# Will this change to a Trainium2 kernel pass its check?

The kernel runs 3 model parts in a row (w2v, aftf, olmo1) on the 8 cores of one Trainium2 chip. It is written with Tile and Bass and kept as a source tree under src/, which a build step joins into one file. The check builds it, runs it in the instruction-level simulator with the race detector on, and compares the outputs with a reference. The source before the change passes.

## The change

~~~diff
--- a/src/schedule.py
+++ b/src/schedule.py
@@ -35,35 +35,37 @@
         w2v_enter.rows_first(K)
         gather(K, "h0_1", "h0_s")
         both = attend.Attend(K, (w2v.A, w2v.B))
-        attend.steps(K, both, 12, qkv.Rest(K, load.project(K) + load.kept(K) + load.after(K) + load.up(K)), head=lambda s: w2v_enter.tiles(K, s))
+        rest = qkv.Rest(K, load.project(K) + load.kept(K) + load.after(K) + load.up(K))
+        attend.steps(K, both, 12, rest, head=lambda s: w2v_enter.tiles(K, s))
         scatter(K, "mixA_d", "mixA_s")
-        attend.steps(K, both, 5, kept=attend.FLIPS)
+        attend.steps(K, both, 5, rest, kept=attend.FLIPS)
         project.matmuls(K, A, aftf_load.rows(K) + olmo1_load.gate_up(K, "up00"))
         project.statistics(K, A)
         project.norm(K, A)
         project.columns(K, A)
         gather(K, "hA_d", "hA_s")
         project.bias(K, A)
-        attend.steps(K, both, 9)
-        scatter(K, "mixB_d", "mixB_s")
+        attend.steps(K, both, 7)
         tables.load(K, ACTF.Gelu_apprx_tanh)
         mlp.run(K, A, range(4), loads=load.down(K) + olmo1_load.vectors(K) + aftf_load.positions(K) + olmo1_load.gate_up(K, "up01"))
         mlp.run(K, A, downs=range(4))
         scatter(K, "pA_d0", "pA_s0")
         mlp.run(K, A, downs=range(4, 8))
         pA = scatter(K, "pA_d1", "pA_s1", later=True)
-        project.matmuls(K, B)
-        project.statistics(K, B)
+        attend.steps(K, both, 4)
         aftf_load.columns(K)
         pA()
+        scatter(K, "mixB_d", "mixB_s")
     with exchange.round_of(K, 5, "x1_d", "hB_d", "mix2_d", "h2_d0", "h2_d1"):
         finish.run(K, A, ("stg2", 0), aftf_load.early(K) + aftf_load.after(K))
         enter.run(K, a["yA"])
         project.columns(K, aftf_groups.ENTER)
         x1 = gather(K, "x1_d", "x1_s", later=True)
+        project.matmuls(K, B)
+        near.weigh(K)
+        project.statistics(K, B)
         project.norm(K, B)
         project.columns(K, B)
-        near.weigh(K)
         near.flip(K)
         olmo1_load.cast(K)
         x1()
--- a/src/w2v/attend.py
+++ b/src/w2v/attend.py
@@ -12,7 +12,7 @@
         yield q - g.spans[b][0], q // 256, q % 256 // 32, (stop - q) // 32
         q = stop
 FLIPS = (4, 6)
-BREAK = 2
+BREAK = 4
 class Attend:
     def __init__(self, K, groups):
         self.K, self.s, self.i = K, None, 0
--- a/src/w2v/enter.py
+++ b/src/w2v/enter.py
@@ -42,10 +42,13 @@
         s.last(s.pe, a["rows0"], a["rows1"], a["ones"], a["ident"], a["xe1"], a["h0_0"], a["wk1"], a["xt0"], a["xt1"], a.pair[2])
         s.last(s.pool, st, a["power"])
         s.free(normal[-1], a["xt0"], a["xt1"], a["xt2"], a["xt3"])
+        s.free(sums, a["sq"], a["xt3"], a["xt4"])
+        for mark in done[0]:
+            s.free(mark, a["h0_0"], a.pair[0])
         for e in (s.act, s.dve):
-            s.last(e, a["h0_0"], a["vec0"], st, a.pair[0], a.pair[3])
+            s.last(e, a["vec0"], st, a.pair[3])
         s.last(s.dve, a["vec1"])
-        s.last(s.act, a["sq"], a["xt3"], a["xt4"], a.pair[2])
+        s.last(s.act, a.pair[2])
 def tiles(K, s):
     nc, a, st = K.nc, K.A, K.A["st1"]
     third = norms.rstd(s, nc, st[:, 4:5, :], EPS, a["power"][:, 0:1], norms.moments(s, nc, st[:, 4, :], D))
--- a/src/w2v/plan.py
+++ b/src/w2v/plan.py
@@ -27,7 +27,7 @@
     "xA": (102 * KB, (64, 1024), F32, 0, 8),
     "xB": (106 * KB, (96, 1024), F32, 0, 13),
     "xAb": (110 * KB, (64, 1024), BF16, 0, 5),
-    "xBb": (112 * KB, (96, 1024), BF16, 0, 7),
+    "xBb": (195 * KB, (96, 1024), BF16, 0, 9),
     "mixA_s": (114 * KB, (128, 8, 64), BF16, 2, 4),
     "mixA_d": (115 * KB, (128, 8, 64), BF16, 0, 4),
     "mixB_s": (116 * KB, (128, 8, 96), BF16, 3, 7),
@@ -52,7 +52,7 @@
     "bd1": (68 * KB, (96, 1024), BF16, 0, 13),
     "st1": (62 * KB + 512, (128, 6, 16), F32, 0, 1),
     "stg1": (197 * KB + 768, (128, 2, 16), F32, 4, 13),
-    "att1": (63 * KB, (128, 22, 4), F32, 2, 6),
+    "att1": (63 * KB, (128, 24, 4), F32, 2, 6),
     "zg": (64 * KB, (96, 1024), BF16, 4, 7),
 }
 
--- a/src/w2v/qkv.py
+++ b/src/w2v/qkv.py
@@ -38,28 +38,24 @@
 def parity(cols, odd):
     return cols.rearrange("p (i two) -> p i two", two=2)[:, :, odd]
 class Rest:
-    CHUNKS = {2: (1, 1), 3: (1, 1), 4: (1, 1), 5: (2, 1), 6: (1, 1), 7: (1, 0), 8: (1, 1), 9: (1, 1), 10: (1, 0), 11: (1, 0)}
+    CHUNKS = {2: (1, 1), 3: (1, 1), 4: (1, 1), 5: (2, 1), 6: (1, 1), 7: (1, 0), 12: (3, 0), 13: (0, 1), 14: (0, 1), 15: (0, 1)}
     WARM = {0: 3, 1: 3, 2: 1}
-    NEEDS = (5, 10, 11)
+    NEEDS = (5, 11, 12)
     def __init__(self, K, loads):
         self.K, self.h0, self.h1, self.marks, self.loads = K, K.A["h0_0"], K.A["h0_1"], [], loads
         self.free = {5: [], 7: []}
         self.pieces = self.all()
     def go(self, s, i, place):
         K, self.s = self.K, s
-        if not place and i in self.NEEDS:
-            s.pe.wait(*self.marks)
         n = self.CHUNKS.get(i, (0, 0))[place]
         for _ in range(n):
             next(self.pieces)
-        if n:
-            s.last(s.pe, self.h0, self.h1, *(K.A[f"w{n}1"] for n in "qkv"))
-            for e in (s.act, s.dve):
-                s.last(e, K.A.pair[2], K.A.pair[3])
+        if not place and i in self.NEEDS:
+            s.pe.wait(*self.marks)
         if place and i in self.WARM:
             warm.matmuls(K, K.A.bank(5), self.WARM[i])
             s.last(s.pe, K.A["ident"], K.A.pair[2])
-    def project(self, bank, cols, w, tokens, by, last=True):
+    def project(self, bank, cols, w, tokens, by, block=1):
         ps = self.K.A.bank(bank)[:, cols]
         self.s.pe.wait(*self.free[bank])
         for k in range(8):
@@ -67,8 +63,10 @@
             if k < 7 and k % by == by - 1:
                 yield
         self.full = self.s.pe.tick(step)
+        self.s.last(self.s.pe, self.K.A[w], self.K.A[f"h0_{block}"])
     def ready(self, bank, mark):
         self.free[bank] = [mark]
+        self.s.last(mark[0], self.K.A.pair[bank // 2])
         self.marks.append(mark)
     def all(self):
         K, h0, h1 = self.K, self.h0, self.h1
@@ -98,7 +96,7 @@
         s.last(s.act, vT)
         self.ready(7, valued(K, s, s.act, 5, 5, ps, s.pe.tick(step)))
         yield
-        yield from self.project(7, slice(0, 320), "wq1", lambda k: parity(h0[:, k, :], 0), 3)
+        yield from self.project(7, slice(0, 320), "wq1", lambda k: parity(h0[:, k, :], 0), 3, block=0)
         self.ready(7, queries(K, self.s, "B", 0, 320, seven[:, 0:320], self.full))
         yield
         yield from self.project(7, slice(0, 192), "wq1", lambda k: self.some(k, 0), 8)
~~~

## Review

No result has been shown yet. The change moves attention steps, the memory of xBb, the timing of the rest of the projections and several frees. What order of phases and rounds does src/schedule.py set before the change?

~~~text
$ cat -n src/schedule.py | sed -n '1,80p'
1	from src.aftf import enter, mix, near
2	from src.aftf import groups as aftf_groups
3	from src.aftf import load as aftf_load
4	from src.aftf import plan as aftf_plan
5	from src.common import arena, consts, exchange, finish, mlp, project, stores, tables, warm
6	from src.common.context import Kernel
7	from src.common.types import ACTF
8	from src.olmo1 import down, gateup
9	from src.olmo1 import enter as olmo1_enter
10	from src.olmo1 import fold as olmo1_fold
11	from src.olmo1 import load as olmo1_load
12	from src.olmo1 import plan as olmo1_plan
13	from src.w2v import attend, load, qkv
14	from src.w2v import enter as w2v_enter
15	from src.w2v import config as w2v
16	from src.w2v import plan as w2v_plan
17	from src.w2v.groups import GROUP
18	PLAN = {**consts.PLAN, **w2v_plan.PLAN, **aftf_plan.PLAN, **olmo1_plan.PLAN}
19	def run(tc, ins, outs):
20	    nc = tc.nc
21	    with nc.sbuf_tensor("arena", [128, arena.SIZE // 4], arena.F32) as slab:
22	        K = Kernel(tc, ins, outs, arena.Arena(nc, slab, PLAN))
23	        with tc.manual_schedule():
24	            stages(K)
25	def stages(K):
26	    a, load_ = K.A, K.stream.issue
27	    A, B, (C, D), P = GROUP["A"], GROUP["B"], aftf_groups.STRIPES, aftf_groups.PROJECT
28	    load_(K, "first", load.first(K))
29	    load.entered(K)
30	    consts.make(K)
31	    qkv.zeros(K)
32	    load_(K, "late_rows", load.late_rows(K))
33	    K.read_rank()
34	    with exchange.round_of(K, 6, "h0_1", "mixA_d", "mixB_d", "hA_d", "pA_d0", "pA_d1"):
35	        w2v_enter.rows_first(K)
36	        gather(K, "h0_1", "h0_s")
37	        both = attend.Attend(K, (w2v.A, w2v.B))
38	        attend.steps(K, both, 12, qkv.Rest(K, load.project(K) + load.kept(K) + load.after(K) + load.up(K)), head=lambda s: w2v_enter.tiles(K, s))
39	        scatter(K, "mixA_d", "mixA_s")
40	        attend.steps(K, both, 5, kept=attend.FLIPS)
41	        project.matmuls(K, A, aftf_load.rows(K) + olmo1_load.gate_up(K, "up00"))
42	        project.statistics(K, A)
43	        project.norm(K, A)
44	        project.columns(K, A)
45	        gather(K, "hA_d", "hA_s")
46	        project.bias(K, A)
47	        attend.steps(K, both, 9)
48	        scatter(K, "mixB_d", "mixB_s")
49	        tables.load(K, ACTF.Gelu_apprx_tanh)
50	        mlp.run(K, A, range(4), loads=load.down(K) + olmo1_load.vectors(K) + aftf_load.positions(K) + olmo1_load.gate_up(K, "up01"))
51	        mlp.run(K, A, downs=range(4))
52	        scatter(K, "pA_d0", "pA_s0")
53	        mlp.run(K, A, downs=range(4, 8))
54	        pA = scatter(K, "pA_d1", "pA_s1", later=True)
55	        project.matmuls(K, B)
56	        project.statistics(K, B)
57	        aftf_load.columns(K)
58	        pA()
59	    with exchange.round_of(K, 5, "x1_d", "hB_d", "mix2_d", "h2_d0", "h2_d1"):
60	        finish.run(K, A, ("stg2", 0), aftf_load.early(K) + aftf_load.after(K))
61	        enter.run(K, a["yA"])
62	        project.columns(K, aftf_groups.ENTER)
63	        x1 = gather(K, "x1_d", "x1_s", later=True)
64	        project.norm(K, B)
65	        project.columns(K, B)
66	        near.weigh(K)
67	        near.flip(K)
68	        olmo1_load.cast(K)
69	        x1()
70	        gather(K, "hB_d", "hB_s")
71	        project.bias(K, B)
72	        warm.run(K, 5)
73	        mix.run(K, aftf_load.late(K) + olmo1_load.gate_up(K, "gate00"))
74	        scatter(K, "mix2_d", "mix2_s")
75	        fold = olmo1_fold.Fold(K, 0)
76	        olmo1_fold.steps(K, fold, 8)
77	        mlp.run(K, B, (0, 1))
78	        project.matmuls(K, P, aftf_load.mlp(K) + olmo1_load.gate_up(K, "gate01"))
79	        project.statistics(K, P)
80	        project.norm(K, P)
~~~

The order was shown: the first round, with 6 transfers, holds the attention of both groups, and mixB_d is scattered at line 48 before pA_d0; the change scatters it last. How does src/w2v/attend.py use the step counter, BREAK, FLIPS and kept?

~~~text
$ cat -n src/w2v/attend.py | sed -n '1,80p'
1	from src.common.section import section
2	from src.common.types import ACTF, ALU, AX
3	from src.w2v.config import BLOCK
4	from src.w2v.load import BV
5	def units(g, b):
6	    q0, n = g.spans[b]
7	    return [(g, b, e, q0 + 128 * i, 128 * i) for i in range(n // 128) for e in range(2)] + [(g, b, None, q0 + n - 64, n - 64)]
8	def pieces(g, b):
9	    q, end = g.spans[b][0], sum(g.spans[b])
10	    while q < end:
11	        stop = min(end, (q // 256 + 1) * 256)
12	        yield q - g.spans[b][0], q // 256, q % 256 // 32, (stop - q) // 32
13	        q = stop
14	FLIPS = (4, 6)
15	BREAK = 2
16	class Attend:
17	    def __init__(self, K, groups):
18	        self.K, self.s, self.i = K, None, 0
19	        first, second = ([u for b in range(2) for u in units(g, b)] for g in groups)
20	        self.todo = first + [None] * BREAK + second
21	        self.exps, self.scaled, self.flipped, self.copied, self.mixed = [], [], [], [], []
22	    def into(self, s):
23	        self.s = s
24	    def ends(self, i):
25	        if not 0 <= i < len(self.todo) or not self.todo[i]:
26	            return False
27	        after = self.todo[i + 1] if i + 1 < len(self.todo) else None
28	        return not after or after[:2] != self.todo[i][:2]
29	    def at(self, i):
30	        return self.todo[i] if 0 <= i < len(self.todo) else None
31	    def step(self, rest=None):
32	        K, s, i, n = self.K, self.s, self.i, len(self.todo)
33	        if self.at(i - 4):
34	            self.copied.append(copy(K, s, self.todo[i - 4], i - 4, *self.flipped[i - 4]))
35	        elif 0 <= i - 4 < n:
36	            self.copied.append(self.copied[-1])
37	        if rest:
38	            rest.go(s, i, 0)
39	        if self.at(i):
40	            self.exps.append(weigh(K, s, self.todo[i], i, self.exps[-2:-1], [m for m, _ in self.flipped[i - 4 : i - 3]]))
41	        elif i < n:
42	            self.exps.append(self.exps[-1])
43	        if rest:
44	            rest.go(s, i, 1)
45	        if self.at(i - 3):
46	            self.flipped.append(flip(K, s, i - 3, FLIPS[(i - 3) % 2], self.scaled[i - 3], self.copied[-2:-1]))
47	        elif 0 <= i - 3 < n:
48	            self.flipped.append((self.flipped[-1][0], FLIPS[(i - 3) % 2]))
49	        if self.at(i - 1):
50	            self.scaled.append(scale(K, s, i - 1, self.exps[i - 1]))
51	        elif 0 <= i - 1 < n:
52	            self.scaled.append(self.scaled[-1])
53	        if self.ends(i - 4):
54	            self.mixed.append(mix(K, s, *self.todo[i - 4][:2], self.copied[-2:], self.mixed[-1:]))
55	        self.i += 1
56	def weigh(K, s, unit, i, pair_free, p_free):
57	    nc, a = K.nc, K.A
58	    g, b, e, q0, _ = unit
59	    q, pair, p, att = a["q" + g.name], a.pair[i % 2], a[f"p{i % 4}"], a["att1"]
60	    st = att[:, i, :]
61	    s.pe.wait(*pair_free)
62	    for half in range(2):
63	        c = BLOCK * b + 320 * half
64	        for e1 in (0, 1) if e is None else (e,):
65	            rows, kT = slice(64 * e1, 64 * e1 + 64), a[f"kT{e1}"]
66	            out, cols = (pair[rows, half, 0:320], slice(q0, q0 + 64)) if e is None else (pair[:, half, 0:320], slice(q0, q0 + 128))
67	            step = nc.tensor.matmul(out, lhsT=q[:, cols], rhs=kT[:, c : c + 320], start=True, stop=True)
68	    s.dve.wait(s.pe.tick(step))
69	    top = s.dve.tick(nc.vector.tensor_reduce(out=st[:, 0:1], in_=pair[:, :, 0:320], axis=AX.XY, op=ALU.max, negate=True))
70	    s.act.wait(top, *p_free)
71	    out = p[:, :].rearrange("p (h c) -> p h c", h=2)
72	    s.last(s.pe, q, a["kT0"], a["kT1"])
73	    s.last(s.act, pair, att, p)
74	    return s.act.tick(nc.scalar.activation(out=out, in_=pair[:, :, 0:320], func=ACTF.Exp, bias=st[:, 0:1], scale=1.0, accum_out=st[:, 1:2]))
75	def scale(K, s, i, ready):
76	    nc, p, att = K.nc, K.A[f"p{i % 4}"], K.A["att1"]
77	    st = att[:, i, :]
78	    s.dve.wait(ready)
79	    s.dve.wait(s.dve.tick(nc.vector.reciprocal(st[:, 2:3], st[:, 1:2])))
80	    s.last(s.dve, p, att)
~~~

The step counter, BREAK of 2 None units and the memory tile att1 indexed by i were shown; in the old code Rest.go, in each call that takes a piece, declares pair 2 and pair 3 last on Act and DVE. What are the pieces of the rest of the projections in src/w2v/qkv.py and how many yields do they make?

~~~text
$ cat -n src/w2v/qkv.py | sed -n '73,150p'
73	    def all(self):
74	        K, h0, h1 = self.K, self.h0, self.h1
75	        first, rest = (lambda k: h1[:, :, 80 * k : 80 * k + 64]), (lambda k: h1[:, :, 80 * k + 64 : 80 * k + 80])
76	        five, seven = K.A.bank(5), K.A.bank(7)
77	        yield from self.project(7, slice(0, 512), "wk1", first, 2)
78	        K.stream.put(K, self.s, self.loads, self.full)
79	        self.ready(7, keys(K, self.s, self.s.act, BLOCK, 512, seven, self.full))
80	        yield
81	        yield from self.project(5, slice(0, 128), "wk1", rest, 8)
82	        yield
83	        yield from self.project(5, slice(128, 320), "wq1", lambda k: self.some(k, 1), 8)
84	        keys(K, self.s, self.s.dve, BLOCK + 512, 128, five[:, 0:128], self.full)
85	        self.ready(5, queries(K, self.s, "A", 320, 192, five[:, 128:320], self.full))
86	        yield
87	        yield from self.project(7, slice(0, 512), "wv1", first, 2)
88	        self.transposed(7, seven, 0, 512)
89	        yield
90	        yield from self.project(5, slice(0, 128), "wv1", rest, 8)
91	        self.transposed(5, five[:, 0:128], 512, 128)
92	        yield
93	        s, vT, ps = self.s, K.A["vT"], K.A.half(7)[:, 0:640]
94	        s.pe.wait(*self.free[5], *self.free[7])
95	        for t in range(5):
96	            step = K.nc.tensor.transpose(ps[:, 128 * t : 128 * t + 128], vT[:, 128 * t : 128 * t + 128], K.A["ident"][:, :])
97	        s.last(s.pe, vT, K.A["ident"])
98	        s.last(s.act, vT)
99	        self.ready(7, valued(K, s, s.act, 5, 5, ps, s.pe.tick(step)))
100	        yield
101	        yield from self.project(7, slice(0, 320), "wq1", lambda k: parity(h0[:, k, :], 0), 3)
102	        self.ready(7, queries(K, self.s, "B", 0, 320, seven[:, 0:320], self.full))
103	        yield
104	        yield from self.project(7, slice(0, 192), "wq1", lambda k: self.some(k, 0), 8)
105	        yield
106	        yield from self.project(7, slice(192, 320), "wq1", lambda k: h1[:, 6:8, 80 * k : 80 * k + 64], 8)
107	        yield
108	        yield from self.project(7, slice(320, 448), "wq1", rest, 8)
109	        self.ready(7, queries(K, self.s, "B", 320, 448, seven[:, 0:448], self.full))
110	        yield
111	    def some(self, k, odd):
112	        return self.h1[:, 0:6, 80 * k : 80 * k + 64].rearrange("p r (i two) -> p r i two", two=2)[:, :, :, odd]
113	    def transposed(self, bank, ps, c, n):
114	        self.s.act.wait(self.full)
115	        self.ready(bank, self.s.act.tick(self.K.nc.scalar.copy(self.K.A["vT"][:, c : c + n], ps)))
~~~

The lines showed 18 pieces; CHUNKS sums to 18 in both versions, the last six now falling in steps 12 to 15. The upper half of src/w2v/attend.py was shown; scale, flip, copy and mix past line 80 were not complete. What do flip, copy, mix and steps wait for and release, and what does kept do?

~~~text
$ cat -n src/w2v/attend.py | sed -n '75,150p'
75	def scale(K, s, i, ready):
76	    nc, p, att = K.nc, K.A[f"p{i % 4}"], K.A["att1"]
77	    st = att[:, i, :]
78	    s.dve.wait(ready)
79	    s.dve.wait(s.dve.tick(nc.vector.reciprocal(st[:, 2:3], st[:, 1:2])))
80	    s.last(s.dve, p, att)
81	    return s.dve.tick(nc.vector.tensor_scalar(out=p[:, :], in0=p[:, :], scalar1=st[:, 2:3], scalar2=None, op0=ALU.mult))
82	def flip(K, s, i, bank, ready, bank_free):
83	    nc, p, ps = K.nc, K.A[f"p{i % 4}"], K.A.half(bank)
84	    s.pe.wait(ready, *bank_free)
85	    for r in range(5):
86	        step = nc.tensor.transpose(ps[:, 128 * r : 128 * r + 128], p[:, 128 * r : 128 * r + 128], K.A["ident"][:, :])
87	    s.last(s.pe, p, K.A["ident"], K.A.pair[bank // 2])
88	    return s.pe.tick(step), bank
89	def copy(K, s, unit, i, ready, bank):
90	    nc, a = K.nc, K.A
91	    _, b, e, _, c = unit
92	    cols = a.half(bank)[:, 0:640].rearrange("p (r t) -> p r t", r=5)
93	    clock, put = (s.dve, nc.vector.tensor_copy) if i % 4 == 3 else (s.act, nc.scalar.copy)
94	    clock.wait(ready)
95	    for e1 in (0, 1) if e is None else (e,):
96	        pT, n = a[f"pT{2 * b + e1}"], 64 if e is None else 128
97	        step = put(pT[:, :, c : c + n], cols[:, :, 64 * e1 : 64 * e1 + 64] if e is None else cols)
98	        s.last(clock, pT, a.pair[bank // 2])
99	    return clock.tick(step)
100	def mix(K, s, g, b, ready, bank_free):
101	    nc, a, n = K.nc, K.A, g.spans[b][1]
102	    out, mixed = a.bank(5)[:, 0:n], a[f"mix{g.name}_s"]
103	    s.pe.wait(*ready, *bank_free)
104	    for r in range(5):
105	        for e in range(2):
106	            rows, pT = slice(64 * e, 64 * e + 64), a[f"pT{2 * b + e}"]
107	            step = nc.tensor.matmul(out[rows, :], lhsT=a["v"][:, 5 * b + r, rows], rhs=pT[:, r, 0:n], start=r == 0, stop=r == 4)
108	            s.last(s.pe, pT, a["v"])
109	    s.dve.wait(s.pe.tick(step))
110	    for c, h, s0, ns in pieces(g, b):
111	        dst, src = mixed[:, s0 : s0 + ns, 32 * h : 32 * h + 32], out[:, c : c + 32 * ns].rearrange("p (s i) -> p s i", i=32)
112	        step = nc.vector.tensor_scalar(out=dst, in0=src, scalar1=a["vec1"][:, BV : BV + 1], scalar2=None, op0=ALU.add)
113	    s.last(s.dve, mixed, a["vec1"], a.pair[2])
114	    return s.dve.tick(step)
115	def steps(K, attend, n, rest=None, kept=FLIPS[:1], head=None):
116	    with section(K, f"attend{attend.i}") as s:
117	        if head:
118	            head(s)
119	        attend.into(s)
120	        for _ in range(n):
121	            attend.step(rest)
122	    assert len(attend.copied) == len(attend.flipped) or attend.flipped[-1][1] in kept, "the transposes of a paused unit would be lost"
~~~

Units and BREAK fix the index of att1. The change moves xBb and widens att1 in src/w2v/plan.py. Which offsets, sizes and phases does that plan give to each tile?

~~~text
$ cat -n src/w2v/plan.py | sed -n '1,70p'
1	from src.common.types import BF16, F32
2	KB = 1024
3	PLAN = {
4	    **{f"xt{t}": ((46 + 2 * t) * KB, (128, 1024), BF16, 0, 0) for t in range(5)},
5	    "xe1": (56 * KB, (80, 1024), BF16, 0, 0),
6	    "sq": (33 * KB, (128, 4, 1024), BF16, 0, 0),
7	    "h0_s": (58 * KB, (128, 8, 80), BF16, 0, 1),
8	    "h0_0": (0, (128, 8, 640), BF16, 0, 2),
9	    "h0_1": (10 * KB, (128, 8, 640), BF16, 0, 2),
10	    "wq1": (121 * KB, (128, 8, 128), BF16, 0, 2),
11	    "wk1": (123 * KB, (128, 8, 128), BF16, 0, 2),
12	    "wv1": (125 * KB, (128, 8, 128), BF16, 0, 2),
13	    "vT": (190 * KB, (128, 640), BF16, 1, 2),
14	    "qA": (135 * KB, (128, 512), BF16, 0, 6),
15	    "qB": (136 * KB, (128, 768), BF16, 0, 6),
16	    "kT0": (137 * KB + 512, (128, 1280), BF16, 0, 5),
17	    "kT1": (159 * KB, (128, 1280), BF16, 0, 5),
18	    "v": (140 * KB, (128, 10, 128), BF16, 0, 6),
19	    "p0": (142 * KB + 512, (128, 640), BF16, 2, 6),
20	    "p1": (142 * KB + 1792, (128, 640), BF16, 2, 6),
21	    "p2": (142 * KB + 3072, (128, 640), BF16, 2, 6),
22	    "p3": (142 * KB + 4352, (128, 640), BF16, 2, 6),
23	    **{f"pT{i}": ((181 * KB, 147 * KB + 512)[i // 2] + 4480 * (i % 2), (128, 5, 448), BF16, 2, 6) for i in range(4)},
24	    "wo1": (70 * KB, (128, 8, 1024), BF16, 0, 7),
25	    "wup1": (86 * KB, (128, 8, 512), BF16, 0, 9),
26	    "wdn1": (94 * KB, (128, 4, 1024), BF16, 0, 11),
27	    "xA": (102 * KB, (64, 1024), F32, 0, 8),
28	    "xB": (106 * KB, (96, 1024), F32, 0, 13),
29	    "xAb": (110 * KB, (64, 1024), BF16, 0, 5),
30	    "xBb": (112 * KB, (96, 1024), BF16, 0, 7),
31	    "mixA_s": (114 * KB, (128, 8, 64), BF16, 2, 4),
32	    "mixA_d": (115 * KB, (128, 8, 64), BF16, 0, 4),
33	    "mixB_s": (116 * KB, (128, 8, 96), BF16, 3, 7),
34	    "mixB_d": (117 * KB + 512, (128, 8, 96), BF16, 0, 7),
35	    "hA_s": (121 * KB, (128, 8, 64), BF16, 4, 6),
36	    "hB_s": (122 * KB, (128, 8, 96), BF16, 7, 9),
37	    "hA_d": (127 * KB, (128, 8, 512), BF16, 0, 6),
38	    "hB_d": (143 * KB, (128, 8, 768), BF16, 7, 9),
39	    "hidA": (159 * KB, (128, 4, 512), BF16, 6, 6),
40	    "hidB": (159 * KB, (128, 4, 768), BF16, 9, 11),
41	    **{f"pA_s{h}": (165 * KB + 4096 * h, (128, 8, 256), BF16, 6, 8) for h in range(2)},
42	    **{f"pA_d{h}": (173 * KB + 4096 * h, (128, 8, 256), BF16, 0, 8) for h in range(2)},
43	    **{f"pB_s{h}": (181 * KB + 6144 * h, (128, 8, 384), BF16, 11, 13) for h in range(2)},
44	    **{f"pB_d{h}": (143 * KB + 6144 * h, (128, 8, 384), BF16, 11, 13) for h in range(2)},
45	    "yA": (193 * KB, (64, 1024), BF16, 8, 10),
46	    "yB": (195 * KB, (96, 1024), BF16, 13, 14),
47	    "rows0": (22 * KB, (1, 2304), BF16, 0, 0),
48	    "rows1": (27 * KB, (1, 2688), BF16, 0, 1),
49	    "vec0": (198 * KB + 576, (128, 18), F32, 0, 2),
50	    "vec1": (197 * KB, (128, 40), F32, 0, 13),
51	    "bo1": (66 * KB, (1, 1024), BF16, 0, 7),
52	    "bd1": (68 * KB, (96, 1024), BF16, 0, 13),
53	    "st1": (62 * KB + 512, (128, 6, 16), F32, 0, 1),
54	    "stg1": (197 * KB + 768, (128, 2, 16), F32, 4, 13),
55	    "att1": (63 * KB, (128, 22, 4), F32, 2, 6),
56	    "zg": (64 * KB, (96, 1024), BF16, 4, 7),
57	}
~~~

The rounds name mixB_d and pA_d0 in one round, and the change orders mixB_d last. How does src/common/exchange.py count and order the transfers?

~~~text
$ cat -n src/common/exchange.py | sed -n '1,60p'
1	from contextlib import contextmanager
2	from concourse import mybir
3	from concourse.replica_groups import get_cc_xor_peer_info
4	from src.common.section import whole
5	from src.common.types import CORES, GROUPS
6	@contextmanager
7	def round_of(K, transfers, *filled):
8	    outs = [whole(K.A[n]) for n in filled]
9	    with K.tc.collective(replica_groups=GROUPS, shared_outs=outs, sems=transfers) as cc:
10	        K.round = (cc, iter(cc.sems))
11	        yield
12	        assert next(K.round[1], None) is None, "the round has transfers left"
13	def send(K, dst, src, later, **how):
14	    cc, sems = K.round
15	    arrived = next(sems)
16	    with K.nc.named_scope("send_" + src.tensor.name):
17	        inc = cc.remote_dma_broadcast_einops(dst, src, remote_sem=arrived, **how)
18	        if later:
19	            return lambda: cc.wait_inc(arrived, inc, acquire=[dst], block_collective=True)
20	        cc.wait_inc(arrived, inc, acquire=[dst])
21	def gather(K, dst, src, later=False):
22	    flat = src if len(src.shape) == 2 else src.rearrange("p k t -> p (k t)")
23	    return send(K, dst, flat, later, repeat="R p c -> S p R c")
24	def scatter(K, dst, src, later=False):
25	    return send(K, dst, src, later, rearrange="R p S c -> S p R c")
26	def to_root(K, dst, parts, queue):
27	    cc, sems = K.round
28	    arrived = next(sems)
29	    for place, src in parts(0):
30	        queue.dma_start(out=place, in_=src)
31	    for arm in K.tc.SwitchCoreId([mybir.EngineType.Pool], n=128):
32	        rank = arm.logical % CORES
33	        if rank:
34	            peer = get_cc_xor_peer_info(arm.logical, rank)
35	            for place, src in parts(rank):
36	                cc.remote_dma(place, src, remote_sem=arrived, pid=peer.peer_pid, routing_id=peer.peer_routing_id, dma_engine_mask=peer.peer_dma_mask)
37	        else:
38	            masks = [get_cc_xor_peer_info(arm.logical + r, r).peer_dma_mask for r in range(1, CORES)]
39	            cc.wait_entry_barrier(synchronizes=[whole(dst)])
40	            cc.wait_inc(arrived, len(parts(0)) * sum(m.bit_count() for m in masks), acquire=[whole(dst)])
~~~

The paused attention would keep bank 4 over the mlp of A. Which banks does src/common/mlp.py use?

~~~text
$ cat -n src/common/mlp.py | sed -n '1,70p'
1	from src.common.section import section
2	from src.common.types import ACTF
3	def chunks(T):
4	    n = 8 if 8 * T <= 512 else 4
5	    return [(r, n) for r in range(0, 8, n)]
6	class Banks:
7	    def __init__(self, K, s):
8	        self.K, self.s, self.i, self.emptied = K, s, 0, []
9	    def take(self, n):
10	        self.s.pe.wait(*self.emptied[-2:-1] if self.i > 1 else ())
11	        self.i += 1
12	        return self.K.A.bank(6 + (self.i - 1) % 2)[:, 0:n]
13	    def give(self, mark):
14	        self.emptied.append(mark)
15	        return mark
16	def up(K, s, p, banks, tiles):
17	    nc, a, T = K.nc, K.A, p.T
18	    h, w, hid = a[p.hd], a[p.wup], a[p.hid]
19	    for j in tiles:
20	        for r0, nr in chunks(T):
21	            ps = banks.take(nr * T)
22	            for k in range(8):
23	                cols = h[:, r0 : r0 + nr, T * k : T * k + T]
24	                mm = nc.tensor.matmul(ps, lhsT=w[:, k, 128 * j : 128 * j + 128], rhs=cols, start=k == 0, stop=k == 7)
25	            s.act.wait(s.pe.tick(mm))
26	            b, out = a[p.vec][:, p.bup + j : p.bup + j + 1], hid[:, j, r0 * T : r0 * T + nr * T]
27	            s.last(s.pe, h, w)
28	            s.last(s.act, hid, a[p.vec], a.pair[3])
29	            banks.give(s.act.tick(nc.scalar.activation(out=out, in_=ps, func=ACTF.Gelu_apprx_tanh, bias=b)))
30	            yield
31	def down(K, s, p, banks, tiles, dve=True):
32	    nc, a, T = K.nc, K.A, p.T
33	    w, hid = a[p.wdn], a[p.hid]
34	    s.pe.wait(*banks.emptied[-1:])
35	    for j in tiles:
36	        for r0, nr in chunks(T):
37	            ps = banks.take(nr * T)
38	            for k in range(4):
39	                mm = nc.tensor.matmul(ps, lhsT=w[:, k, 128 * j : 128 * j + 128], rhs=hid[:, k, r0 * T : r0 * T + nr * T], start=k == 0, stop=k == 3)
40	            e, copy = (s.dve, nc.vector.tensor_copy) if dve and banks.i % 2 == 0 else (s.act, nc.scalar.copy)
41	            e.wait(s.pe.tick(mm))
42	            out = a[f"{p.ps}{j // 4}"]
43	            s.last(s.pe, w, hid)
44	            s.last(e, out, a.pair[3])
45	            banks.give(e.tick(copy(out[:, r0 : r0 + nr, T * (j % 4) : T * (j % 4) + T], ps.rearrange("p (s t) -> p s t", t=T))))
46	            yield
47	def run(K, p, ups=(), downs=(), loads=(), dve=True):
48	    a = K.A
49	    with section(K, f"mlp_{p.hid}_{len(ups)}{len(downs)}") as s:
50	        banks = Banks(K, s)
51	        for steps in (up(K, s, p, banks, ups), down(K, s, p, banks, downs, dve)):
52	            for _ in steps:
53	                if banks.i == 1:
54	                    K.stream.put(K, s, loads, (s.pe, 1))
~~~

The plan of src/w2v/plan.py was shown; h0_0 at 0 and h0_1 at 10 KB end at phase 2 there. Which olmo1 tiles lie at 0 to 20 KB and from which stage?

~~~text
$ cat -n src/olmo1/plan.py | sed -n '1,45p'
1	from src.common.types import BF16, F32
2	KB = 1024
3	AT = {"gate00": 0, "gate01": 8, "up00": 46, "up01": 54, "gate10": 16, "gate11": 86, "up10": 8, "up11": 54}
4	SPAN = {"gate00": (3, 15), "up00": (3, 15), "gate01": (3, 12), "up01": (3, 11), "gate10": (13, 16), "up10": (13, 16), "gate11": (13, 16), "up11": (12, 16)}
5	DOWN = {"dn00": (70, 13), "dn01": (78, 13), "dn10": (165, 16), "dn11": (26, 16)}
6	PLAN = {
7	    **{n: (o * KB, (128, 8, 512), BF16, *SPAN[n]) for n, o in AT.items()},
8	    **{n: (o * KB, (128, 2, 2048), BF16, since, 17) for n, (o, since) in DOWN.items()},
9	    **{f"ft0{i}": ((16 + i) * KB, (128, 512), BF16, 6, 12) for i in range(3)},
10	    **{f"ft1{i}": ((102 + i) * KB, (128, 512), BF16, 9, 16) for i in range(3)},
11	    "z3_s": (67 * KB, (128, 8, 32), BF16, 15, 16),
12	    "z3_d": (135 * KB, (128, 8, 256), BF16, 11, 16),
13	    **{f"hid3_s{q}": ((62 + q) * KB, (128, 2, 256), BF16, 16, 17) for q in range(4)},
14	    "sg0": (193 * KB, (128, 256), F32, 16, 16),
15	    "sg1": (194 * KB, (128, 256), F32, 16, 16),
16	    "y1T": (66 * KB, (128, 256), BF16, 15, 17),
17	    "p3_s0": (102 * KB, (128, 8, 384), BF16, 17, 17),
18	    "p3_s1": (114 * KB, (128, 8, 128), BF16, 17, 17),
19	    "p3_d0": (127 * KB, (128, 8, 384), BF16, 16, 17),
20	    "p3_d1": (133 * KB, (128, 8, 128), BF16, 16, 17),
21	    "y3T0": (67 * KB, (128, 384), BF16, 17, 17),
22	    "y3T1": (66 * KB + 512, (128, 128), BF16, 17, 17),
23	    "y3_0": (121 * KB, (32, 1536), BF16, 17, 17),
24	    "y3_1": (124 * KB, (32, 512), BF16, 17, 17),
25	    "vec3": (197 * KB + 320, (128, 16), F32, 0, 15),
26	    "vec3_b": (197 * KB + 384, (128, 16), BF16, 0, 5),
27	}
~~~

Which tiles of src/aftf/plan.py share bytes with xBb at 195 KB or with zg, bo1, wo1 and mixB_d?

~~~text
$ cat -n src/aftf/plan.py | sed -n '1,60p'
1	from src.common.types import BF16, F32
2	KB = 1024
3	PLAN = {
4	    "pos": (42 * KB, (128, 4, 512), BF16, 6, 9),
5	    "nearT": (156 * KB + 256, (128, 1280), BF16, 0, 10),
6	    "wq2": (22 * KB, (128, 8, 128), BF16, 8, 10),
7	    "wk2": (24 * KB, (128, 8, 128), BF16, 8, 10),
8	    "wv2": (20 * KB, (128, 8, 128), BF16, 8, 10),
9	    "wup2": (26 * KB, (128, 8, 512), BF16, 8, 14),
10	    "wdn2": (34 * KB, (128, 4, 1024), BF16, 8, 14),
11	    "wo2": (70 * KB, (128, 8, 1024), BF16, 8, 12),
12	    "x1_s": (123 * KB + 512, (128, 8, 64), BF16, 8, 10),
13	    "x1_d": (135 * KB, (128, 8, 512), BF16, 7, 10),
14	    "heT": (62 * KB, (128, 512), BF16, 10, 10),
15	    "hvT": (63 * KB, (128, 512), BF16, 10, 10),
16	    "sig": (64 * KB, (128, 512), BF16, 10, 10),
17	    "heN": (65 * KB, (128, 4, 128), BF16, 10, 10),
18	    "hvN": (66 * KB, (128, 4, 128), BF16, 10, 10),
19	    "rden": (114 * KB, (128, 512), F32, 10, 10),
20	    "mix2_s": (119 * KB, (128, 8, 64), BF16, 10, 12),
21	    "mix2_d": (120 * KB, (128, 8, 64), BF16, 10, 12),
22	    "xC": (110 * KB, (64, 1024), F32, 8, 15),
23	    "zg2": (205 * KB, (64, 1024), BF16, 8, 15),
24	    **{f"h2_s{h}": (124 * KB + 512 + 512 * h, (128, 8, 32), BF16, 12, 14) for h in range(2)},
25	    **{f"h2_d{h}": ((127 + 4 * h) * KB, (128, 8, 256), BF16, 10, 14) for h in range(2)},
26	    **{f"hid2_{h}": ((155 + 2 * h) * KB, (128, 4, 256), BF16, 14, 14) for h in range(2)},
27	    **{f"p2_{h}_s{j}": ((165 + 8 * h + 2 * j) * KB, (128, 8, 128), BF16, 14, 15) for h in range(2) for j in range(2)},
28	    **{f"p2_{h}_d{j}": ((169 + 8 * h + 2 * j) * KB, (128, 8, 128), BF16, 10, 15) for h in range(2) for j in range(2)},
29	    "y2": (42 * KB, (64, 1024), BF16, 15, 17),
30	    "bo2": (199 * KB, (64, 1024), BF16, 5, 8),
31	    "bd2": (201 * KB, (64, 1024), BF16, 5, 15),
32	    "vec2": (197 * KB + 160, (128, 40), F32, 0, 15),
33	    "rows2": (32 * KB + 256, (1, 4992), BF16, 1, 7),
34	    "stg2": (197 * KB + 512, (128, 3, 16), F32, 4, 15),
35	    "negmax": (198 * KB + 512, (128, 8), F32, 0, 10),
36	    "bkrow": (198 * KB + 128, (1, 128), BF16, 0, 10),
37	}
~~~

AT puts gate00 at 0 to 8 KB from stage 3, over h0_0, which line 8 of src/w2v/plan.py declares only to stage 2; xC at 110 to 114 KB explains why xBb moved. Where do the libraries define wait_inc and the option block_collective, which decides how mixB_d as last transfer is ordered?

~~~text
$ grep -rnE 'block_collective|def wait_inc|def tile_critical|def collective' lib/concourse
(library or docs, not printed)
~~~

The plan has gate00 over h0_0 at 0 to 8 KB, and up10 and gate01 from 8 KB. Where is each gate_up load issued, and which names does the whole of src/ give to it, to decide whether one precedes steps 12 to 15?

~~~text
$ grep -rnE 'gate_up|stream\.put|load_\(|h0_0|h0_1|wq1' src
src/olmo1/gateup.py:18:                    K.stream.put(K, s, loads, full)
src/olmo1/load.py:6:def gate_up(K, *names):
src/schedule.py:28:    load_(K, "first", load.first(K))
src/schedule.py:32:    load_(K, "late_rows", load.late_rows(K))
src/schedule.py:34:    with exchange.round_of(K, 6, "h0_1", "mixA_d", "mixB_d", "hA_d", "pA_d0", "pA_d1"):
src/schedule.py:36:        gather(K, "h0_1", "h0_s")
src/schedule.py:41:        project.matmuls(K, A, aftf_load.rows(K) + olmo1_load.gate_up(K, "up00"))
src/schedule.py:50:        mlp.run(K, A, range(4), loads=load.down(K) + olmo1_load.vectors(K) + aftf_load.positions(K) + olmo1_load.gate_up(K, "up01"))
src/schedule.py:73:        mix.run(K, aftf_load.late(K) + olmo1_load.gate_up(K, "gate00"))
src/schedule.py:78:        project.matmuls(K, P, aftf_load.mlp(K) + olmo1_load.gate_up(K, "gate01"))
src/schedule.py:90:        mlp.run(K, C, range(4), range(4), loads=olmo1_load.gate_up(K, "up11", "up10", "gate10"))
src/schedule.py:95:        finish.run(K, C, ("stg2", 2), olmo1_load.gate_up(K, "gate11") + olmo1_load.down(K, "dn00"))
src/common/mlp.py:54:                    K.stream.put(K, s, loads, (s.pe, 1))
src/common/project.py:16:                    K.stream.put(K, s, loads, s.pe.tick(mm))
src/common/finish.py:14:            K.stream.put(K, s, () if h else loads, full)
src/aftf/mix.py:34:        K.stream.put(K, s, loads, full)
src/w2v/plan.py:8:    "h0_0": (0, (128, 8, 640), BF16, 0, 2),
src/w2v/plan.py:9:    "h0_1": (10 * KB, (128, 8, 640), BF16, 0, 2),
src/w2v/plan.py:10:    "wq1": (121 * KB, (128, 8, 128), BF16, 0, 2),
src/w2v/enter.py:42:        s.last(s.pe, a["rows0"], a["rows1"], a["ones"], a["ident"], a["xe1"], a["h0_0"], a["wk1"], a["xt0"], a["xt1"], a.pair[2])
src/w2v/enter.py:46:            s.last(e, a["h0_0"], a["vec0"], st, a.pair[0], a.pair[3])
src/w2v/enter.py:68:    s.last(s.pe, a["ident"], a["h0_0"], *(a[f"w{n}1"] for n in "qkv"), *(a[f"xt{t}"] for t in (2, 3, 4)))
src/w2v/enter.py:71:        s.last(e, a["h0_0"], a["vec0"], *a.pair)
src/w2v/enter.py:93:    return [[empty(K, s, clock, K.A["h0_0"][:, k, c : c + n], chunk(K, 2 * g, k, n), k, full) for k in ks][-1] for clock, ks in halves(s)]
src/w2v/enter.py:120:    return s.pe.tick(qkv.features(K, K.A.bank(4)[:, 0:n], "wk1", lambda k: K.A["h0_0"][:, k, c : c + n]))
src/w2v/enter.py:127:    return s.pe.tick(qkv.features(K, K.A.bank(5)[:, 0 : n // 2], "wq1", lambda k: qkv.parity(K.A["h0_0"][:, k, c : c + n], 1)))
src/w2v/enter.py:134:    return s.pe.tick(qkv.values(K, ps, lambda k: K.A["h0_0"][:, k, 128 * t : 128 * t + 128]))
src/w2v/qkv.py:45:        self.K, self.h0, self.h1, self.marks, self.loads = K, K.A["h0_0"], K.A["h0_1"], [], loads
src/w2v/qkv.py:78:        K.stream.put(K, self.s, self.loads, self.full)
src/w2v/qkv.py:83:        yield from self.project(5, slice(128, 320), "wq1", lambda k: self.some(k, 1), 8)
src/w2v/qkv.py:101:        yield from self.project(7, slice(0, 320), "wq1", lambda k: parity(h0[:, k, :], 0), 3)
src/w2v/qkv.py:104:        yield from self.project(7, slice(0, 192), "wq1", lambda k: self.some(k, 0), 8)
src/w2v/qkv.py:106:        yield from self.project(7, slice(192, 320), "wq1", lambda k: h1[:, 6:8, 80 * k : 80 * k + 64], 8)
src/w2v/qkv.py:108:        yield from self.project(7, slice(320, 448), "wq1", rest, 8)
~~~

The mlp is on banks 6 and 7, so bank 4 is untouched there, and gate00 is issued at mix.run. The question on the last transfer stays with lines 727 to 806 of lib/concourse/tile.py, which the grep named for wait_inc itself; pA's executed wait stands before the send of mixB_d. What may a send after an executed wait still assume, and what does the wait that executes nothing hand on to its reader?

~~~text
$ cat -n lib/concourse/tile.py | sed -n '727,806p'
(library or docs, not printed)
~~~

pA's arrivals do not need mixB_d. The lines of src/w2v/config.py and the lowering of the frees were not read and stay open. Does the check confirm a pass?

## Verdict

1. The change sets BREAK to 4, moves the last six Rest pieces to steps 12 to 15, pauses attention over the mlp of A, and moves the B projection behind finish and enter.
2. CHUNKS sums to 18, matching the yields of qkv.py 77-110. Step 12 emits the first qB queries, then waits for the marks. The last queries are issued at step 15; unit 17 opens the next section (12 + 5).
3. Bank 7 is guarded by free[7] within a section. Between sections pair 3 is declared by ready and by the copies.
4. The entries of todo number 8 + 4 + 12 = 24, the 4 being the breaks, so att1 fits: 63 KB plus 384 bytes ends before zg at 64 KB.
5. The pause after step 23 leaves unit 20 in bank 4; mlp.py 12 takes banks 6 and 7. hidA overlaps kT1, whose last reader, weigh of unit 23, is earlier.
6. xC overlaps old xBb at 112 KB, and xBb now lies at 195 to 197 KB; yB comes at stage 13. gate00 over h0_0 loads in mix.run, after the uses.
7. The heaviest risk is mixB_d sent last: pA's wait does not need it. The lowering of the frees is open, likely sound.

Forecast: passes.

## The check

~~~text
tile_stack_w2v_aftf_olmo1.py: 39 modules, 1448 lines
Relative error of output 0 in the simulator: 3.680e-03
Relative error of output 1 in the simulator: 4.888e-03
Relative error of output 2 in the simulator: 5.939e-03
1 passed
~~~

## What the pass rests on

The check passed, with the largest relative error 5.939e-03, so the forecast held. The change rests on the bytes of xBb: enter.run writes xC at 110 to 114 KB before statistics of B reads xBb. Does the kernel report a read of bytes last written through xC when xBb returns to 112 KB with its old stages?

The place of xBb at 195 KB keeps the kept input rows of group B alive until statistics of B, which now follows enter.run. With xBb back at 112 KB and stages 0 to 7, the arena check accepts the plan, but gpsimd in src/aftf/enter.py line 12 writes xC over 110 to 114 KB first. The DVE add in src/common/project.py line 25 should then read xBb at 112 to 114 KB from bytes last written through xC, an ordered but wrong read.

~~~diff
--- a/src/w2v/plan.py
+++ b/src/w2v/plan.py
@@ -27,7 +27,7 @@
     "xA": (102 * KB, (64, 1024), F32, 0, 8),
     "xB": (106 * KB, (96, 1024), F32, 0, 13),
     "xAb": (110 * KB, (64, 1024), BF16, 0, 5),
-    "xBb": (195 * KB, (96, 1024), BF16, 0, 9),
+    "xBb": (112 * KB, (96, 1024), BF16, 0, 7),
     "mixA_s": (114 * KB, (128, 8, 64), BF16, 2, 4),
     "mixA_d": (115 * KB, (128, 8, 64), BF16, 0, 4),
     "mixB_s": (116 * KB, (128, 8, 96), BF16, 3, 7),
~~~

bad read: the build passes, and the simulator refuses the DVE tensor_tensor of statistics of B, because xBb potentially conflicts with xC, written by gpsimd in enter_aftf.

~~~text
tile_stack_w2v_aftf_olmo1.py: 39 modules, 1448 lines
E   concourse.bass_interp.WorkerFailure: Worker process crashed during simulation: 1 (exit code 1), 2 (exit code 1), 3 (exit code 1), 4 (exit code 1), 5 (exit code 1), 6 (exit code 1), 7 (exit code 1), 8 (exit code 1)
E   Worker 1 raised RuntimeError: Attempt to read data for sbuf tensor timed_kernel/xBb_132 (id: 45) accessed memory that's potentially conflicting with
E     - timed_kernel/xC_181 (debug: Some(OpDebugInfo(OpDebugInfoData { op_name: None, tensorizer_id: None, filename: Some("tile_stack_w2v_aftf_olmo1.py"), lineno: Some(415), bass_funcname: Some("common_arena__Arena.__init__"), kernel_name: Some("test_tile_stack_w2v_aftf_olmo1:timed_kernel"), 
E    [len(self.mem_ids) = 154]
E   caused by RuntimeError: in instruction I-1699: OpDebugInfo(OpDebugInfoData { op_name: None, tensorizer_id: None, filename: Some("tile_stack_w2v_aftf_olmo1.py"), lineno: Some(595), bass_funcname: Some("common_project__statistics"), kernel_name: Some("test_tile_stack_w2v_aftf_olmo1:timed_kernel/stats_xB"), 
E   (The other workers' errors are in this exception's `raised`, and on stderr.)
1 failed
~~~

## Why

In src/schedule.py the change puts statistics of B behind enter.run, which writes xC at 110 to 114 KB. In src/w2v/plan.py it also moves xBb from 112 KB to 195 KB, clear of xC, and the changed kernel passed. With only xBb put back at 112 KB and stages 0 to 7, the simulator refused the read of xBb in stats_xB as potentially conflicting with xC. The runs do not isolate the attention pause, the later Rest pieces, the frees in src/w2v/enter.py, or mixB_d as the last transfer. In these runs and in the source before the change, the kernel passed where no write of xC reached the bytes of xBb before statistics of B read them, and failed where one did.

Read before the verdict: src/schedule.py:1-80, src/w2v/attend.py:1-80, src/w2v/qkv.py:73-150, src/w2v/attend.py:75-150, src/w2v/plan.py:1-70, src/common/exchange.py:1-60, src/common/mlp.py:1-70, src/olmo1/plan.py:1-45, src/aftf/plan.py:1-60, lib/concourse/tile.py:727-806.
